# Will this change to a Trainium2 kernel pass its check?

The kernel runs 3 model parts in a row (unet, mamba780, pythia1b) on the 8 cores of one Trainium2 chip. It is written with Tile and Bass and kept as a source tree under src/, which a build step joins into one file. The check builds it, runs it in the instruction-level simulator with the race detector on, and compares the outputs with a reference. The source before the change passes.

## The change

~~~diff
--- a/src/mamba/layer.py
+++ b/src/mamba/layer.py
@@ -14,14 +14,11 @@
     tail.partial(k)
     gather(k.tc, [(a["ma.pays"][:, :, :].bitcast(WORDS), a["ma.pay"][:, :].bitcast(WORDS), "R p n -> S p R n", None)])
     prep.wrap(k)
-    def fill(s, part):
-        if not part:
-            return mix.rest(k, s)
+    tail.finish(k, lambda s, part: rows.partial(k, s, 0, 4) if part else mix.rest(k, s))
+def more_rows(k, s, part):
+    if not part:
         mix.squares(k, s)
-        rows.partial(k, s, 0, 4)
-    tail.finish(k, fill)
-def more_rows(k, s, part):
-    rows.partial(k, s, *((4, 7), (7, 12))[part])
+    rows.partial(k, s, *((4, 6), (6, 12))[part])
 def exchange_rows(k):
     part, parts = (k.arena[n][:, :, :].bitcast(WORDS) for n in ("ma.part", "ma.parts"))
     scatter(k.tc, parts, part.rearrange("p s x -> p (s x)"), "R p (S x) -> S p R x", stream=ROWS)
--- a/src/mamba/mix.py
+++ b/src/mamba/mix.py
@@ -2,6 +2,7 @@
 from src.common.pe import group
 from src.common.pe import turn as turn_tiles
 from src.common.arena import F32
+from src.common.tables import LOGS, preload
 from src.mamba.config import HEADS, IN, POS, SEG, TAIL, VAL
 from src.mamba.plan import G_O, SQUARES
 ALU = mybir.AluOpType
@@ -67,6 +68,7 @@
             s.pe.done(wz, h)
         s.dve.hold(T, faded)
         made.append(heads(k, s, m, False))
+    preload(k, LOGS)
     for m in range(VAL):
         gate(k, s, m, *made[m], cols, gated[m])
     tensors = [a["ma." + n] for n in ("uc", "sg", "y", "y2", "yg", "vd", "fade", "link")]
--- a/src/mamba/project.py
+++ b/src/mamba/project.py
@@ -1,6 +1,7 @@
 from concourse import mybir
 from src.common.pe import group
 from src.common.tables import EXP, SILU, SOFTPLUS, preload
+from src.common.warm import busy
 from src.mamba import decay, mix, plan, prep
 from src.mamba.config import GET, HEADS, IN, POS, PUT, TAIL, TAPS, VAL
 ALU = mybir.AluOpType
@@ -115,6 +116,7 @@
         mix.turn(k, s, 2, soft)
         s.dve.hold(T, max(faded, *s.values))
         made = [mix.heads(k, s, m, True) for m in range(VAL)]
+        busy(k, s, 5)
         for m in range(VAL):
             mix.gate(k, s, m, made[-1][0], made[m][1], slice(POS - TAIL, POS), gated)
         s.dve.owns(up)
--- a/src/mamba/tail.py
+++ b/src/mamba/tail.py
@@ -2,7 +2,7 @@
 from src.common.arena import F32
 from src.common.norm import rsqrt_act
 from src.common.pe import group
-from src.common.tables import LOGS, SILU, preload
+from src.common.tables import SILU, preload
 from src.mamba.config import INNER, POS, TAIL, VAL
 ALU = mybir.AluOpType
 PART, SUM = 3, 4
@@ -31,13 +31,13 @@
     with k.sections.open("ma.finish") as s:
         preload(k, SILU)
         fill(s, 0)
-        preload(k, LOGS)
         s.pe.up(group(T, bank[:, 0:N], ((a["ident"][:, :], pays[:, r, 0:N]) for r in range(8))))
         s.dve.up(V.tensor_reduce(out=tot[:, :], in_=squares(pays[:, :, :]).rearrange("p r c -> p c r"), axis=mybir.AxisListType.X, op=ALU.add))
         s.dve.hold(nc.scalar)
         rsqrt_act(k, s, tot[:, :], tot[:, :], 1.0 / INNER)
         s.act.hold(V)
         s.pe.hold(V)
+        fill(s, 1)
         sums = bank[:, 0:N].rearrange("p (n t) -> p n t", t=TAIL)
         scale = tot[:, 0:TAIL].unsqueeze(1).to_broadcast([128, 12, TAIL])
         mid = a["ma.mid"]
@@ -47,7 +47,6 @@
         s.dve.chain(V)
         s.dve.up(V.tensor_copy(out=xp[:, 12:16, :], in_=xp[:, 0:4, :]))
         s.dve.done(xp)
-        fill(s, 1)
         s.pe.owns(a["ident"])
         s.dve.owns(mid, res)
         s.all_own(pays, tot, bank)
~~~

## Review

The change moves fill calls, the LOGS preload, the squares call and adds busy in src/mamba/project.py. Which tiles and waits does src/mamba/tail.py set around fill?

~~~text
$ cat -n src/mamba/tail.py | sed -n '1,75p'
1	from concourse import mybir
2	from src.common.arena import F32
3	from src.common.norm import rsqrt_act
4	from src.common.pe import group
5	from src.common.tables import LOGS, SILU, preload
6	from src.mamba.config import INNER, POS, TAIL, VAL
7	ALU = mybir.AluOpType
8	PART, SUM = 3, 4
9	N = 12 * TAIL
10	def squares(pay):
11	    return pay.bitcast(F32)[..., N // 2 : N // 2 + TAIL]
12	def partial(k):
13	    nc, a = k.nc, k.arena
14	    T, V, y2, yg, wo, ones, pay = nc.tensor, nc.vector, a["ma.y2"], a["ma.yg"], a["ma.wo"], a["ones"], a["ma.pay"]
15	    bank, last = a.bank[PART], slice(POS - TAIL, POS)
16	    with k.sections.open("ma.partial") as s:
17	        tiles = range(VAL)
18	        group(T, bank[:, N : N + TAIL], ((ones[:, :], y2[:, m, last]) for m in tiles))
19	        for n in range(12):
20	            ins = group(T, bank[:, TAIL * n : TAIL * n + TAIL], ((wo[:, m, 128 * n : 128 * n + 128], yg[:, m, last]) for m in tiles))
21	        s.pe.hold(V, s.pe.up(ins))
22	        s.dve.up(V.tensor_copy(out=pay[:, 0:N], in_=bank[:, 0:N]))
23	        s.dve.up(V.tensor_copy(out=squares(pay[:, :]), in_=bank[:, N : N + TAIL]))
24	        s.dve.done(pay)
25	        s.pe.owns(y2, yg, wo, ones)
26	        s.all_own(bank)
27	def finish(k, fill):
28	    nc, a = k.nc, k.arena
29	    T, V, pays, tot, xp, res = nc.tensor, nc.vector, a["ma.pays"], a["ma.tot"], a["xp"], a["ma.res"]
30	    bank = a.bank[SUM]
31	    with k.sections.open("ma.finish") as s:
32	        preload(k, SILU)
33	        fill(s, 0)
34	        preload(k, LOGS)
35	        s.pe.up(group(T, bank[:, 0:N], ((a["ident"][:, :], pays[:, r, 0:N]) for r in range(8))))
36	        s.dve.up(V.tensor_reduce(out=tot[:, :], in_=squares(pays[:, :, :]).rearrange("p r c -> p c r"), axis=mybir.AxisListType.X, op=ALU.add))
37	        s.dve.hold(nc.scalar)
38	        rsqrt_act(k, s, tot[:, :], tot[:, :], 1.0 / INNER)
39	        s.act.hold(V)
40	        s.pe.hold(V)
41	        sums = bank[:, 0:N].rearrange("p (n t) -> p n t", t=TAIL)
42	        scale = tot[:, 0:TAIL].unsqueeze(1).to_broadcast([128, 12, TAIL])
43	        mid = a["ma.mid"]
44	        s.dve.up(V.tensor_tensor(out=mid[:, :, :], in0=sums, in1=scale, op=ALU.mult))
45	        s.dve.chain(V)
46	        s.dve.up(V.tensor_tensor(out=xp[:, 0:12, :], in0=mid[:, :, :], in1=res[:, :, :], op=ALU.add))
47	        s.dve.chain(V)
48	        s.dve.up(V.tensor_copy(out=xp[:, 12:16, :], in_=xp[:, 0:4, :]))
49	        s.dve.done(xp)
50	        fill(s, 1)
51	        s.pe.owns(a["ident"])
52	        s.dve.owns(mid, res)
53	        s.all_own(pays, tot, bank)
~~~

The diff alone shows fill moved in src/mamba/tail.py. In which order does src/mamba/layer.py call the pieces?

~~~text
$ cat -n src/mamba/layer.py | sed -n '1,70p'
1	from concourse import mybir
2	from src.common.exchange import gather, scatter
3	from src.mamba import mix, prep, project, rows, setup, tail
4	from src.mamba.config import CH, GROUP
5	WORDS = mybir.dt.int32
6	ROWS = "rows"
7	def enter(k):
8	    prep.run(k)
9	    setup.blank(k)
10	def body(k):
11	    project.run(k)
12	def share(k):
13	    a = k.arena
14	    tail.partial(k)
15	    gather(k.tc, [(a["ma.pays"][:, :, :].bitcast(WORDS), a["ma.pay"][:, :].bitcast(WORDS), "R p n -> S p R n", None)])
16	    prep.wrap(k)
17	    def fill(s, part):
18	        if not part:
19	            return mix.rest(k, s)
20	        mix.squares(k, s)
21	        rows.partial(k, s, 0, 4)
22	    tail.finish(k, fill)
23	def more_rows(k, s, part):
24	    rows.partial(k, s, *((4, 7), (7, 12))[part])
25	def exchange_rows(k):
26	    part, parts = (k.arena[n][:, :, :].bitcast(WORDS) for n in ("ma.part", "ma.parts"))
27	    scatter(k.tc, parts, part.rearrange("p s x -> p (s x)"), "R p (S x) -> S p R x", stream=ROWS)
28	def finish_rows(k, s):
29	    rows.finish(k, s, k.vpid)
30	def last(k):
31	    a = k.arena
32	    def part(i):
33	        rows = a[f"ma.y1.{i}"]
34	        return rows[:, :], a[f"ma.y1s{i}"][:, :], lambda r: rows[:, GROUP * r : GROUP * r + GROUP]
35	    return [part(i) for i in range(3)]
36	def store(k, outs):
37	    a, q = k.arena, k.nc.sync
38	    rows = lambda i, cols: outs[1][128 * i : 128 * i + 128, cols]
39	    with k.tc.If(k.pid == 0):
40	        for i in range(3):
41	            q.dma_start(out=rows(i, slice(0, GROUP)), in_=a[f"ma.y1s{i}"][:, :])
42	        for i in range(3):
43	            q.dma_start(out=rows(i, slice(GROUP, CH)), in_=a[f"ma.y1.{i}"][:, GROUP:CH])
~~~

The diff adds a preload in src/mamba/mix.py before the gate loop. What do heads, gate and rest in src/mamba/mix.py read and write, and on which engines?

~~~text
$ cat -n src/mamba/mix.py | sed -n '1,80p'
1	from concourse import mybir
2	from src.common.pe import group
3	from src.common.pe import turn as turn_tiles
4	from src.common.arena import F32
5	from src.mamba.config import HEADS, IN, POS, SEG, TAIL, VAL
6	from src.mamba.plan import G_O, SQUARES
7	ALU = mybir.AluOpType
8	ACT = mybir.ActivationFunctionType
9	TURN, LAST = (2, 3), 6
10	GATE, SUM, SQ = (0, 1), (6, 7, 2), 3
11	REST = POS - TAIL
12	def turn(k, s, m, soft):
13	    nc, a = k.nc, k.arena
14	    T, V, uc, vd, dt, half = nc.tensor, nc.vector, a["ma.uc"], a["ma.vd"], a["ma.dt"], a.half(TURN[m % 2])
15	    s.act.hold(T, soft[m])
16	    if m == 2:
17	        s.dve.hold(T, s.values[0])
18	    s.pe.hold(V, s.pe.up(turn_tiles(T, half, (uc[:, m, 128 * i : 128 * i + 128] for i in range(3)), a["ident"][:, :])))
19	    heads = lambda ap: ap.rearrange("p i (h e) -> p i h e", e=64)
20	    step = dt[:, :, 2 * m : 2 * m + 2].unsqueeze(3).to_broadcast([128, 3, 2, 64])
21	    src = half[:, 0:POS].rearrange("p (i c) -> p i c", i=3)
22	    s.values.append(s.dve.up(V.tensor_tensor(out=heads(vd[:, :, 128 * m : 128 * m + 128]), in0=heads(src), in1=step, op=ALU.mult)))
23	def spans(tail):
24	    return [(SEG[i + 1] - TAIL, SEG[i + 1]) if tail else (SEG[i], SEG[i + 1] - TAIL) for i in range(3)]
25	def fade(k, s, first, last, tail):
26	    a, V = k.arena, k.nc.vector
27	    for lo, hi in spans(tail):
28	        part = a["ma.fade"][:, first:last, lo:hi]
29	        n = s.dve.up(V.tensor_tensor(out=part, in0=part, in1=a["ma.link"][:, lo:hi].unsqueeze(1).to_broadcast([128, last - first, hi - lo]), op=ALU.mult))
30	    return n
31	def heads(k, s, m, tail):
32	    a, T = k.arena, k.nc.tensor
33	    bank, at = (a.bank[LAST], TAIL * m) if tail else (a.bank[SUM[m]], 0)
34	    for b in (0, 1):
35	        head = 2 * m + b
36	        for i, (lo, hi) in enumerate(spans(tail)):
37	            out = bank[64 * b : 64 * b + 64, at : at + TAIL] if tail else bank[64 * b : 64 * b + 64, 128 * i : REST]
38	            ins = T.matmul(out, lhsT=a["ma.vd"][:, i, 64 * head : 64 * head + 64], rhs=a["ma.fade"][:, head, lo:hi], start=i == 0, stop=i == 2)
39	    return s.pe.up(ins), bank[:, at : at + (TAIL if tail else REST)]
40	def gate(k, s, m, summed, sums, cols, gated):
41	    nc, a = k.nc, k.arena
42	    V, A = nc.vector, nc.scalar
43	    uc, sg, y, y2, yg, col = (a["ma." + n] for n in ("uc", "sg", "y", "y2", "yg", "col"))
44	    s.pe.hold(V, summed)
45	    s.dve.up(V.scalar_tensor_tensor(out=y2[:, m, cols], in0=uc[:, m, cols], scalar=a["ma.skip"][:, m : m + 1], in1=sums, op0=ALU.mult, op1=ALU.add))
46	    s.dve.chain(V)
47	    s.act.hold(V, gated)
48	    s.dve.hold(A, s.dve.up(V.tensor_tensor(out=y[:, m, cols], in0=y2[:, m, cols], in1=sg[:, m, cols], op=ALU.mult)))
49	    s.act.up(A.activation(out=y2[:, m, cols], in_=y[:, m, cols], func=ACT.Square))
50	    s.act.up(A.activation(out=yg[:, m, cols], in_=y[:, m, cols], func=ACT.Copy, scale=col[:, G_O + m : G_O + m + 1]))
51	def rest(k, s):
52	    nc, a = k.nc, k.arena
53	    T, A, V, h, wz, sg, R = nc.tensor, nc.scalar, nc.vector, a["ma.h"], a["ma.wz"], a["ma.sg"], a["ma.R"]
54	    scaled, gated, made, cols = [], [], [], slice(0, REST)
55	    def project(m):
56	        if m >= 2:
57	            s.dve.hold(T, scaled[m - 2])
58	        out = a.bank[GATE[m % 2]][:, 0:REST]
59	        s.pe.hold(V, s.pe.up(group(T, out, ((wz[:, c, 128 * m : 128 * m + 128], h[:, c, cols]) for c in range(IN)))))
60	        scaled.append(s.dve.up(V.tensor_tensor(out=sg[:, m, cols], in0=out, in1=R[:, cols], op=ALU.mult)))
61	        s.dve.hold(A, scaled[m])
62	        gated.append(s.act.up(A.activation(out=sg[:, m, cols], in_=sg[:, m, cols], func=ACT.Silu)))
63	    for m in range(VAL):
64	        faded = fade(k, s, 2 * m, 2 * m + 2, False)
65	        project(m)
66	        if m == VAL - 1:
67	            s.pe.done(wz, h)
68	        s.dve.hold(T, faded)
69	        made.append(heads(k, s, m, False))
70	    for m in range(VAL):
71	        gate(k, s, m, *made[m], cols, gated[m])
72	    tensors = [a["ma." + n] for n in ("uc", "sg", "y", "y2", "yg", "vd", "fade", "link")]
73	    s.act.owns(a["ma.col"])
74	    s.dve.owns(R, a["ma.skip"])
75	    for line in (s.pe, s.act, s.dve):
76	        line.owns(*tensors[0:5], *(a.bank[b] for b in SUM))
77	    s.pe.owns(*tensors[5:7], *(a.bank[b] for b in GATE))
78	    s.dve.owns(*tensors[6:8], *(a.bank[b] for b in GATE))
79	def squares(k, s):
80	    a, T, V, acc = k.arena, k.nc.tensor, k.nc.vector, k.arena.bank[SQ]
~~~

In src/mamba/mix.py rest writes y2 and yg in gate with the accumulators in banks 6, 7, 2, and squares uses bank 3. What does squares wait for and declare, in the lines after 79?

~~~text
$ cat -n src/mamba/mix.py | sed -n '79,110p'
79	def squares(k, s):
80	    a, T, V, acc = k.arena, k.nc.tensor, k.nc.vector, k.arena.bank[SQ]
81	    s.act.hold(T)
82	    for i in range(3):
83	        ins = group(T, acc[:, i : i + 1], ((a["ma.y2"][:, m, 128 * i : 128 * i + 128], a["ones"][:, 0:1]) for m in range(VAL)))
84	    s.pe.hold(V, s.pe.up(ins))
85	    out = a["ma.part"][:, :, :].bitcast(F32)[:, :, SQUARES // 2 : SQUARES // 2 + 3]
86	    s.dve.up(V.tensor_copy(out=out, in_=acc[:, 0:3].unsqueeze(1).to_broadcast([128, 8, 3])))
87	    s.pe.owns(a["ma.y2"], a["ones"], acc)
88	    s.dve.owns(a["ma.part"], acc)
~~~

src/mamba/layer.py splits rows.partial by a range of chunks, now 0 to 4, 4 to 6 and 6 to 12. Which banks, tiles and waits does src/mamba/rows.py use for each range?

~~~text
$ cat -n src/mamba/rows.py | sed -n '1,80p'
1	import concourse.bass as bass
2	from concourse import mybir
3	from src.common.arena import F32
4	from src.common.norm import rsqrt
5	from src.common.pe import group
6	from src.mamba.config import EPS, GROUP, INNER, VAL
7	from src.mamba.plan import SQUARES
8	ALU = mybir.AluOpType
9	BANKS = (5, 7)
10	def partial(k, s, first, last):
11	    nc, a = k.nc, k.arena
12	    T, A, yg, wo, part = nc.tensor, nc.scalar, a["ma.yg"], a["ma.wo"], a["ma.part"]
13	    freed = s.rows
14	    for n in range(first, last):
15	        at, (i, n) = len(freed), divmod(n, 4)
16	        bank = a.bank[BANKS[at % 2]]
17	        if at >= 2:
18	            s.act.hold(T, freed[at - 2])
19	        terms = ((yg[:, m, 128 * i : 128 * i + 128], wo[:, m, 384 * n : 384 * n + 384]) for m in range(VAL))
20	        s.pe.hold(A, s.pe.up(group(T, bank[:, 0:384], terms)))
21	        out = part[:, 2 * n : 2 * n + 2, GROUP * i : GROUP * i + GROUP]
22	        freed.append(s.act.up(A.copy(out=out, in_=bank[:, 0:384].rearrange("p (s c) -> p s c", c=GROUP))))
23	        s.act.owns(bank)
24	        s.pe.owns(bank)
25	    s.pe.owns(yg, wo)
26	    s.act.owns(part)
27	def finish(k, s, pid):
28	    nc, a = k.nc, k.arena
29	    V, tot, parts, half, total = nc.vector, a["ma.rms"], a["ma.parts"], a["ma.half"], a["ma.total"]
30	    up = s.dve.up
31	    squares = parts[:, :, :].bitcast(F32)[:, :, SQUARES // 2 : SQUARES // 2 + 3].rearrange("p r c -> p c r")
32	    up(V.tensor_reduce(out=tot[:, :], in_=squares, axis=mybir.AxisListType.X, op=ALU.add))
33	    s.dve.hold(nc.gpsimd)
34	    rsqrt(k, s, tot[:, :], tot[:, :], EPS, 1.0 / INNER)
35	    up(V.tensor_tensor(out=half[:, :, :], in0=parts[:, 0:4, 0:SQUARES], in1=parts[:, 4:8, 0:SQUARES], op=ALU.add))
36	    s.dve.chain(V)
37	    up(V.tensor_tensor(out=half[:, 0:2, :], in0=half[:, 0:2, :], in1=half[:, 2:4, :], op=ALU.add))
38	    s.dve.chain(V)
39	    up(V.tensor_tensor(out=total[:, :], in0=half[:, 0, :], in1=half[:, 1, :], op=ALU.add))
40	    s.dve.chain(V)
41	    s.pool.hold(V)
42	    for i in range(3):
43	        y0 = a[f"y0.{i}"]
44	        up(V.scalar_tensor_tensor(
45	            out=a[f"ma.y1s{i}"][:, :], in0=total[:, GROUP * i : GROUP * i + GROUP], scalar=tot[:, i : i + 1], in1=y0[:, bass.ds(pid * GROUP, GROUP)], op0=ALU.mult, op1=ALU.add))
46	        s.dve.done(a[f"ma.y1s{i}"])
47	        s.dve.owns(y0)
48	    s.dve.owns(tot, parts, half, total)
49	    s.pool.owns(tot)
~~~

The diff imports busy from src/common/warm.py, a file not shown so far. Which bank, operands, waits and ownership does busy set?

~~~text
$ cat -n src/common/warm.py | sed -n '1,60p'
1	def warm(k, name, count, bank=7):
2	    with k.sections.open(name) as s:
3	        busy(k, s, count, bank)
4	def busy(k, s, count, bank=7):
5	    a, T = k.arena, k.nc.tensor
6	    for _ in range(count):
7	        ins = T.matmul(a.bank[bank][:, :], lhsT=a["ident"][:, :], rhs=a["blank"][:, :], start=True, stop=True)
8	    s.pe.up(ins)
9	    s.pe.owns(a["ident"], a["blank"], a.bank[bank])
~~~

The diff places busy between heads and gate in src/mamba/project.py. What stands around that point, and which engines and banks are held by the section there?

~~~text
$ cat -n src/mamba/project.py | sed -n '60,139p'
60	            return soften_gates
61	        def links():
62	            s.act.hold(T, soft[GET])
63	            b0, b1 = a.bank[4], a.bank[5]
64	            s.act.hold(T, spent[-1])
65	            for i, out in enumerate((b0[:, 0:POS], b1[:, 0:256], b1[:, 256:384])):
66	                ins = T.matmul(out, lhsT=uc[:, PUT, 128 * i : 128 * i + 128], rhs=uc[:, GET, 128 * i : POS], start=True, stop=True)
67	            s.pe.hold(A, s.pe.up(ins))
68	            s.act.up(A.copy(out=link[:, 0:384], in_=b0[:, 0:384]))
69	            s.act.up(A.copy(out=link[:, 384:768], in_=b1[:, 0:384]))
70	            return s.act.n
71	        def spread(m):
72	            for head in (2 * m, 2 * m + 1):
73	                decay.spread(k, s, head, ready, spent)
74	        turned = {}
75	        preload(k, SOFTPLUS)
76	        projected = decay.project(k, s)
77	        matmuls(wu, 128 * PUT)
78	        keep = prep.scale(k, s)
79	        ready = decay.steps(k, s, projected)
80	        preload(k, EXP)
81	        summed = decay.sums(k, s, ready)
82	        matmuls(wu, 128 * GET)
83	        keep()
84	        scale(x[:, 0, :])
85	        ready = decay.turn(k, s, summed)
86	        spread(0)
87	        convolve(PUT, True)
88	        scale(x[:, 1, :])
89	        matmuls(wu, 0)
90	        convolve(GET, True)
91	        spread(1)
92	        matmuls(wu, 128)
93	        convolve(0)
94	        spread(2)
95	        matmuls(wu, 256)
96	        s.pe.done(wu)
97	        scale(up[:, 0, 3 : 3 + POS])
98	        scale(up[:, 1, 3 : 3 + POS])
99	        preload(k, SILU)
100	        soften(PUT)
101	        soften(GET)
102	        soften_gates = gates()
103	        linked = links()
104	        convolve_pe(1, a.bank[3])
105	        soften(0)
106	        soften(1)
107	        s.act.hold(T, linked)
108	        convolve_pe(2, a.bank[5])
109	        mix.turn(k, s, 0, soft)
110	        soften(2)
111	        mix.turn(k, s, 1, soft)
112	        gated = soften_gates()
113	        s.act.hold(V, linked)
114	        faded = mix.fade(k, s, 0, HEADS, True)
115	        mix.turn(k, s, 2, soft)
116	        s.dve.hold(T, max(faded, *s.values))
117	        made = [mix.heads(k, s, m, True) for m in range(VAL)]
118	        for m in range(VAL):
119	            mix.gate(k, s, m, made[-1][0], made[m][1], slice(POS - TAIL, POS), gated)
120	        s.dve.owns(up)
121	        s.pe.owns(diag, up, wz, h, a["ma.wdt"], a["ones"], a["ones32"], a["upto"], a["eye"], a["sel"], a["mask"], a["ident"])
122	        s.act.owns(col)
123	        s.dve.owns(a["ma.na"], a["ma.per"], a["ma.rs"], a["ma.skip"], a["eye"], R, x, link, col)
124	        s.act.owns(link)
125	        s.all_own(acc, uc, sg, fade, *(a["ma." + n] for n in ("dt", "dta", "d3", "dg", "nrun", "R3", "r3", "vd", "y", "y2", "yg")), *a.bank)
~~~

The printed lines did not show where section methods live. Which files of src define sections.open, hold, chain, owns, done, up and all_own, and the preload function?

~~~text
$ grep -rnE 'def (open|hold|chain|owns|done|up|all_own|preload|group|turn|rsqrt_act|busy|gather|scatter)\b|^class ' src
src/mamba/mix.py:12:def turn(k, s, m, soft):
src/mamba/decay.py:49:def turn(k, s, ready):
src/pythia/load.py:22:def up(k, ins):
src/common/norm.py:13:def rsqrt_act(k, s, out, src, scale):
src/common/warm.py:4:def busy(k, s, count, bank=7):
src/common/kit.py:5:class Kit:
src/common/arena.py:26:class Arena:
src/common/stream.py:3:class Stream:
src/common/stream.py:21:    def group(self, name, rows, queue=None):
src/common/tables.py:3:def preload(k, name):
src/common/order.py:6:class Count:
src/common/order.py:9:    def up(self, ins, by=1):
src/common/order.py:13:    def hold(self, engine, n=None):
src/common/order.py:17:    def owns(self, *tensors):
src/common/order.py:19:    def done(self, *tensors):
src/common/order.py:21:    def chain(self, engine):
src/common/order.py:23:class Section:
src/common/order.py:29:    def all_own(self, *tensors):
src/common/order.py:33:class Sections:
src/common/order.py:38:    def open(self, name):
src/common/columns.py:1:def turn(k, name, rows, count, cols, bank):
src/common/exchange.py:6:def gather(tc, *parts, stream=None, many=False):
src/common/exchange.py:19:def scatter(tc, dst, src, pattern, stream=None):
src/common/pe.py:1:def group(T, out, terms, first=True, last=True):
src/common/pe.py:6:def turn(T, half, tiles, ident, width=128, at=0):
src/unet/norm.py:9:class Rows:
src/unet/norm.py:12:    def turn(self, i):
src/unet/norm.py:109:        def turn(i, j):
src/unet/attend.py:39:        def turn(u):
src/unet/qkv.py:9:class Heads:
src/build.py:43:class Module:
~~~

The grep places Count, Section and Sections in src/common/order.py. What does each of hold, up, owns, done and chain emit, and do sections insert waits inside themselves?

~~~text
$ cat -n src/common/order.py | sed -n '1,80p'
1	from contextlib import contextmanager
2	SETS = 6
3	LINES = ("pe", "act", "dve", "pool", "aux")
4	def views(tensors):
5	    return [t[:] for t in {t.name: t for t in tensors}.values()]
6	class Count:
7	    def __init__(self, tc, name):
8	        self.sem, self.n, self.tensors, self.early = tc.alloc_semaphore(name), 0, [], {}
9	    def up(self, ins, by=1):
10	        ins.then_inc(self.sem, by)
11	        self.n += by
12	        return self.n
13	    def hold(self, engine, n=None):
14	        n = self.n if n is None else n
15	        if n > 0:
16	            engine.wait_ge(self.sem, n)
17	    def owns(self, *tensors):
18	        self.tensors += tensors
19	    def done(self, *tensors):
20	        self.early.setdefault(self.n, []).extend(tensors)
21	    def chain(self, engine):
22	        self.hold(engine)
23	class Section:
24	    def __init__(self, counts):
25	        for c in counts:
26	            c.n, c.tensors, c.early = 0, [], {}
27	        self.pe, self.act, self.dve, self.pool, self.aux = counts
28	        self.rows, self.values, self.sums = [], [], []
29	    def all_own(self, *tensors):
30	        for c in (self.pe, self.act, self.dve, self.pool, self.aux):
31	            if c.n:
32	                c.owns(*tensors)
33	class Sections:
34	    def __init__(self, tc):
35	        self.tc, self.turn = tc, 0
36	        self.sets = [[Count(tc, f"{line}{i}") for line in LINES] for i in range(SETS)]
37	    @contextmanager
38	    def open(self, name):
39	        counts = self.sets[self.turn % SETS]
40	        self.turn += 1
41	        done, s, nc = {}, Section(counts), self.tc.nc
42	        with self.tc.tile_critical(name=name, done=done):
43	            yield s
44	            for c, engine in zip(counts, (nc.tensor, nc.scalar, nc.vector, nc.gpsimd)):
45	                if c.n in c.early and c.tensors:
46	                    c.hold(engine)
47	                    c.up(engine.nop())
48	            for c in counts:
49	                for n, tensors in sorted({**c.early, **({c.n: c.early.get(c.n, []) + c.tensors} if c.n else {})}.items()):
50	                    done[(c.sem, n)] = views(tensors)
~~~

The grep places rsqrt_act in src/common/norm.py at line 13, between rest and the moved fill. Does it put any wait on the tensor engine?

~~~text
$ cat -n src/common/norm.py | sed -n '1,45p'
1	from concourse import mybir
2	ALU = mybir.AluOpType
3	ACT = mybir.ActivationFunctionType
4	def rsqrt(k, s, out, src, eps, scale=None):
5	    P = k.nc.gpsimd
6	    n, w = out.shape[0], out.free_size()
7	    first, op = (0.0, ALU.max) if scale is None else (scale, ALU.mult)
8	    s.pool.up(P.tensor_scalar(out=out, in0=src, scalar1=first, scalar2=eps, op0=op, op1=ALU.add))
9	    s.pool.chain(P)
10	    power = k.arena["power"]
11	    s.pool.owns(power)
12	    return s.pool.up(P.tensor_tensor(out=out, in0=out, in1=power[0:n, 0:w], op=ALU.pow))
13	def rsqrt_act(k, s, out, src, scale):
14	    A, eps = k.nc.scalar, k.arena["eps5"]
15	    s.act.up(A.activation(out=out, in_=src, func=ACT.Ln, bias=eps[0 : out.shape[0], :], scale=scale))
16	    s.act.chain(A)
17	    s.act.owns(eps)
18	    return s.act.up(A.activation(out=out, in_=out, func=ACT.Exp, scale=-0.5))
~~~

src/common/order.py emits explicit waits, and rsqrt_act puts none on the tensor engine. Open: busy on bank 7, the moved partial on yg and bank 7. Which banks does src/mamba/decay.py use?

~~~text
$ cat -n src/mamba/decay.py | sed -n '1,80p'
1	from concourse import mybir
2	from src.common.pe import group
3	from src.common.pe import turn as turn_tiles
4	from src.mamba.config import IN, POS, SEG
5	ALU = mybir.AluOpType
6	ACT = mybir.ActivationFunctionType
7	DT, COL, ROW = 2, 3, 2
8	PAIRS = ((4, 5), (6, 7))
9	def project(k, s):
10	    a, T = k.arena, k.nc.tensor
11	    for i in range(3):
12	        ins = group(T, a.bank[DT][:, 6 * i : 6 * i + 6], ((a["ma.h"][:, c, 128 * i : 128 * i + 128], a["ma.wdt"][:, c, :]) for c in range(IN)))
13	    return s.pe.up(ins)
14	def steps(k, s, projected):
15	    nc, a = k.nc, k.arena
16	    V, dt, dta = nc.vector, a["ma.dt"], a["ma.dta"]
17	    bank, flat = a.bank[DT], dt[:, :, :].rearrange("p i h -> p (i h)")
18	    s.pe.hold(V, projected)
19	    for i in range(3):
20	        s.dve.up(V.scalar_tensor_tensor(out=dt[:, i, :], in0=bank[:, 6 * i : 6 * i + 6], scalar=a["ma.rs"][:, i : i + 1], in1=a["ma.per"][:, 12:18], op0=ALU.mult, op1=ALU.add))
21	    s.dve.hold(nc.scalar)
22	    s.act.hold(V, s.act.up(nc.scalar.activation(out=flat, in_=flat, func=ACT.Softplus)))
23	    rate, d3 = a["ma.na"][:, :].unsqueeze(1).to_broadcast([128, 3, 6]), a["ma.d3"]
24	    s.dve.up(V.tensor_tensor(out=dta[:, :, :], in0=dt[:, :, :], in1=rate, op=ALU.mult))
25	    s.dve.chain(V)
26	    return split(k, s, lambda term: d3[:, :, 6 * term : 6 * term + 6], dta[:, :, :])
27	def split(k, s, out, rest):
28	    V = k.nc.vector
29	    for term in range(3):
30	        ready = s.dve.up(V.tensor_copy(out=out(term), in_=rest))
31	        s.dve.chain(V)
32	        if term < 2:
33	            s.dve.up(V.tensor_tensor(out=rest, in0=rest, in1=out(term), op=ALU.subtract))
34	            s.dve.chain(V)
35	    return ready
36	def sums(k, s, ready):
37	    nc, a = k.nc, k.arena
38	    T, V, d3, upto, nrun, col, run = nc.tensor, nc.vector, a["ma.d3"], a["upto"], a["ma.nrun"], a.bank[COL], a["ma.dta"]
39	    flat = lambda t: t[:, :, :].rearrange("p i h -> p (i h)")
40	    s.dve.hold(T, ready)
41	    for i in range(3):
42	        terms = ((upto if r == i else a["ones"], d3[:, r, 6 * term : 6 * term + 6]) for r in range(i + 1) for term in range(3))
43	        ins = group(T, col[:, 6 * i : 6 * i + 6], ((lhs[:, :], rhs) for lhs, rhs in terms))
44	    s.pe.hold(V, s.pe.up(ins))
45	    s.dve.up(V.tensor_copy(out=flat(run), in_=col[:, 0:18]))
46	    s.dve.up(V.tensor_scalar_mul(flat(nrun), col[:, 0:18], -1.0))
47	    s.dve.chain(V)
48	    return split(k, s, lambda term: a["ma.r3"][:, :, 32 * term : 32 * term + 6], run[:, :, :])
49	def turn(k, s, ready):
50	    nc, a = k.nc, k.arena
51	    half = a.half(ROW)
52	    s.dve.hold(nc.tensor, ready)
53	    s.pe.hold(nc.vector, s.pe.up(turn_tiles(nc.tensor, half, (a["ma.r3"][:, i, :] for i in range(3)), a["ident"][:, :])))
54	    return s.dve.up(nc.vector.tensor_copy(out=a["ma.R3"][:, :], in_=half[0:96, 0:POS]))
55	def spread(k, s, h, ready, spent):
56	    nc, a = k.nc, k.arena
57	    T, A, R3, sel = nc.tensor, nc.scalar, a["ma.R3"], a["sel"]
58	    s.dve.hold(T, ready)
59	    if h >= 2:
60	        s.act.hold(T, spent[h - 2])
61	    banks = [a.bank[b] for b in PAIRS[h % 2]]
62	    marks = []
63	    for i in range(3):
64	        n, out = POS - 128 * i, banks[0][:, 0:POS] if i == 0 else banks[1][:, 256 * (i - 1) : 256 * (i - 1) + POS - 128 * i]
65	        T.matmul(out, lhsT=sel[:, h, :], rhs=R3[:, 128 * i : POS], start=True, stop=False)
66	        ins = T.matmul(out[:, 0:128], lhsT=a["ident"][:, :], rhs=a["mask"][:, :], start=False, stop=True)
67	        if i != 1:
68	            marks.append(s.pe.up(ins))
69	    for i in range(3):
70	        s.pe.hold(A, marks[min(i, 1)])
71	        src = banks[0][:, 0:POS] if i == 0 else banks[1][:, 256 * (i - 1) : 256 * (i - 1) + POS - 128 * i]
72	        n = s.act.up(A.activation(out=a["ma.fade"][:, h, SEG[i] : SEG[i + 1]], in_=src, func=ACT.Exp, bias=a["ma.nrun"][:, i, h : h + 1], scale=1.0))
73	    spent.append(n)
~~~

decay.py line 60 with links line 64 makes the PE wait for the last ACT reader of bank 7 before busy. Nothing read makes the PE wait between rest and the moved partial. Does the check report the race on yg or bank 7 in ma.finish?

## Verdict

1. The change moves squares out of ma.finish into more_rows, runs rows.partial 0 to 4 before the final scaling, moves the LOGS preload and adds busy on bank 7.
2. busy: decay.spread uses banks 6 and 7 for odd heads; ACT reads them. links (project.py 64) holds the PE for spent[-1], the last head, before busy.
3. yg: in rest, gate (mix.py 50) writes yg on ACT. Before, squares began with s.act.hold(T) (mix.py 81), so the PE waited for all of ACT's gates before rows.partial read yg. Now between heads and rows.partial the PE runs the identity group alone; the holds in tail.py 37, 39 and 40 are on ACT and DVE, and rows.py 17 holds the PE from its third chunk on. Chunk 0 reads yg unordered with ACT.
4. bank 7: heads m = 1 put its sums there and DVE reads them in gate (mix.py 45). Chunk 1 writes bank 7 on the PE; the old hold on ACT covered this through the hold of ACT on DVE (line 48). That is lost too.
5. Weightiest: step 3, a race between PE reads and ACT writes.

Forecast: data race.

## The check

~~~text
tile_stack_unet_mamba780_pythia1b.py: 45 modules, 1951 lines
E   concourse.bass_interp.WorkerRaceCondition: Worker process crashed during simulation: 1 (exit code 1), 2 (exit code 1), 3 (exit code 1), 4 (exit code 1), 5 (exit code 1), 6 (exit code 1), 7 (exit code 1), 8 (exit code 1)
E   Worker 1 raised bass_rust.RaceCondition: Single-core race (core 0)
E   READ(timed_kernel/ma_yg_229) without proper synchronization with prior op WRITE(timed_kernel/ma_yg_229) which is Activation instruction #113, but this READ is only synchronized with Activation instructions through #108.
E   Prior Instruction I-2635 : ACT Activation out=[dt.bfloat16@timed_kernel/ma_yg_229_set:[[1152, 128], [1, 360]]] in=[dt.bfloat16@timed_kernel/ma_y_227_set:[[1152, 128], [1, 360]], 0, dt.float32@timed_kernel/ma_col_210_set+12:[[35, 128], [1, 1]], 0] func=ActivationFunctionType.Copy  update:S[act3]++1 layer=timed_kernel
E   Current Instruction I-2667 :  PE Matmult wait:S[pe1]>=14 out=[dt.float32@bank5_set:[[512, 128], [1, 384]]] in=[dt.bfloat16@timed_kernel/ma_wo_208_set:[[4608, 128], [1, 384]], dt.bfloat16@timed_kernel/ma_yg_229_set:[[1152, 128], [1, 128]]] start_tensor_calc=True stop_tensor_calc=False tile_size=(128, 128) tile_position=(0, 0)  layer=timed_kernel
E   Prior WRITE AP: PhysicalAccessPattern(ap=[[1152, 128], [1, 360]], offset=0, dtype=dt.bfloat16, dynamic_ap_info=None, memref='timed_kernel/ma_yg_229', memsetref='timed_kernel/ma_yg_229_set', shape_register=None, bass_ap=None)
E   Current READ AP: PhysicalAccessPattern(ap=[[1152, 128], [1, 128]], offset=0, dtype=dt.bfloat16, dynamic_ap_info=None, memref='timed_kernel/ma_yg_229', memsetref='timed_kernel/ma_yg_229_set', shape_register=None, bass_ap=None)
E   Shadow view of prior WRITE:1829
E   Shadow view of current READ:1858
E   Prior Instruction Traceback:
E     File "test_sim_stack_unet_mamba780_pythia1b.py", line 1161, in test_tile_stack_unet_mamba780_pythia1b
E       _rtest()
E     File "test_sim_stack_unet_mamba780_pythia1b.py", line 867, in test_tile_stack_unet_mamba780_pythia1b
E       _ret = tile_stack_unet_mamba780_pythia1b_kernel(tc, ins, outs)
E     File "src/main.py:16, in tile_stack_unet_mamba780_pythia1b_kernel
E       schedule__run(tc, ins, outs)
E     File "src/schedule.py:70, in schedule__run
E       mamba_layer__share(k)
E     File "src/mamba/layer.py:17, in mamba_layer__share
E       mamba_tail__finish(k, lambda s, part: mamba_rows__partial(k, s, 0, 4) if part else mamba_mix__rest(k, s))
E     File "src/mamba/tail.py:33, in mamba_tail__finish
E       fill(s, 0)
E     File "src/mamba/layer.py:17, in <lambda>
E       mamba_tail__finish(k, lambda s, part: mamba_rows__partial(k, s, 0, 4) if part else mamba_mix__rest(k, s))
E     File "src/mamba/mix.py:73, in mamba_mix__rest
E       mamba_mix__gate(k, s, m, *made[m], cols, gated[m])
E     File "src/mamba/mix.py:51, in mamba_mix__gate
E       s.act.up(A.activation(out=yg[:, m, cols], in_=y[:, m, cols], func=mamba_mix__ACT.Copy, scale=col[:, mamba_plan__G_O + m : mamba_plan__G_O + m + 1]))
E   Current Instruction Traceback:
E     File "test_sim_stack_unet_mamba780_pythia1b.py", line 1161, in test_tile_stack_unet_mamba780_pythia1b
E       _rtest()
E     File "test_sim_stack_unet_mamba780_pythia1b.py", line 867, in test_tile_stack_unet_mamba780_pythia1b
E       _ret = tile_stack_unet_mamba780_pythia1b_kernel(tc, ins, outs)
E     File "src/main.py:16, in tile_stack_unet_mamba780_pythia1b_kernel
E       schedule__run(tc, ins, outs)
E     File "src/schedule.py:70, in schedule__run
E       mamba_layer__share(k)
E     File "src/mamba/layer.py:17, in mamba_layer__share
E       mamba_tail__finish(k, lambda s, part: mamba_rows__partial(k, s, 0, 4) if part else mamba_mix__rest(k, s))
E     File "src/mamba/tail.py:40, in mamba_tail__finish
...
E     File "src/common/pe.py:4, in common_pe__group
E       ins = T.matmul(out, lhsT=lhs, rhs=rhs, start=first and n == 0, stop=last and n == len(terms) - 1)
E   caused by RuntimeError: in instruction I-2667: OpDebugInfo(OpDebugInfoData { op_name: None, tensorizer_id: None, filename: Some("tile_stack_unet_mamba780_pythia1b.py"), lineno: Some(270), bass_funcname: Some("common_pe__group"), kernel_name: Some("test_tile_stack_unet_mamba780_pythia1b:timed_kernel"), 
E   (The other workers' errors are in this exception's `raised`, and on stderr.)
1 failed
~~~

## Finding the cause

The message names PE Matmult I-2667 reading yg with ACT instructions known only through #108, while the Copy of gate is #113. The same change moves reads of y2 to more_rows. Where does src/pythia/plan.py place the py tensors in zone u?

~~~text
$ cat -n src/pythia/plan.py | sed -n '1,40p'
1	from src.common.arena import BF16, F32
2	from src.pythia.config import B, DOWN, HEAD, IN, PART, PAST, UP
3	VECTORS = (("g_a", IN), ("b_a", IN), ("g_m", IN), ("b_m", IN), ("b_o", IN), ("b_down", IN), ("b_up", UP), ("b_q", PART), ("b_k", PART), ("b_v", PART))
4	ROWS = sum(n for _, n in VECTORS)
5	def at(name):
6	    first = 0
7	    for n, rows in VECTORS:
8	        if n == name:
9	            return first, first + rows
10	        first += rows
11	def weights(a):
12	    a.pack("w3", 0, *((f"py.{n}", [128, IN, HEAD], BF16) for n in ("wq", "wk", "wv")), ("py.wo", [128, PART, 2048], BF16))
13	    a.pack("kv", 0, ("py.keys", [128, PART, B, PAST], BF16), ("py.v", [128, B, HEAD], BF16))
14	    a.pack("w3", 0, *((f"py.raw{i}", [128, B // 2, HEAD], BF16) for i in (0, 1)))
15	    a.pack("u", 0, ("py.wup", [128, IN, 1024], BF16))
16	    a.pack("w1", 0, *((f"py.wdown{i}", [128, DOWN[i + 1] - DOWN[i], 2048], BF16) for i in range(3)))
17	    a.pack(
18	        "vec", 3200,
19	        ("py.rows", [ROWS, 128], BF16), ("py.col", [128, ROWS], F32), ("py.turn", [128, 2], BF16), ("py.bq", [128, PART], F32),
20	    )
21	def place(a):
22	    small = [128, PART, B]
23	    a.pack(
24	        "u", 59456,
25	        ("py.x2", [128, 12, B], BF16), ("py.mean", [128, B], F32), ("py.var", [128, B], F32), ("py.c", [128, IN, B], F32), ("py.cm", [128, IN, B], F32),
26	        ("py.ha", [128, IN, B], BF16), ("py.hm", [128, IN, B], BF16), ("py.q", small, BF16), ("py.k", small, BF16), ("py.vn", small, F32), ("py.kq", small, F32),
27	        ("py.sT", [128, B], F32), ("py.nm", [B, 1], F32), ("py.tot", [B, 1], F32), ("py.e", [B, PAST + 1], F32), ("py.p", [B, PAST + 1], BF16),
28	        ("py.pT", [128, B], BF16), ("py.dg", [B, B], BF16), ("py.t", small, F32), ("py.mix", small, BF16), ("py.pre", [128, UP, B], F32), ("py.hid", [128, UP, B], BF16),
29	        ("py.xb", [128, IN, B], F32), ("py.part", [128, IN, B], BF16), ("py.y", [128, IN, B], BF16),
30	    )
31	    a.pack("u", 43232, ("py.all", [128, 8, IN * B], BF16))
32	    a.pack("kv", 0, ("py.rowsout", [B, 2048], BF16))
~~~

Which bytes does receive in src/pythia/setup.py write?

~~~text
$ cat -n src/pythia/setup.py | sed -n '1,60p'
1	from concourse import mybir
2	from src.common import columns
3	from src.pythia.config import PART, SCALE
4	from src.pythia.plan import ROWS, at
5	ALU = mybir.AluOpType
6	KEYS = (5, 6, 7)
7	def receive(k):
8	    with k.sections.open("py.receive") as s:
9	        s.pool.up(k.nc.gpsimd.memset(k.arena["py.all"][:, :, :], 0.0))
10	        s.pool.owns(k.arena["py.all"])
11	def blank(k):
12	    with k.sections.open("py.blank") as s:
13	        turn = k.arena["py.turn"]
14	        s.pool.up(k.nc.gpsimd.memset(turn[:, 0:1], 1.0))
15	        s.pool.up(k.nc.gpsimd.memset(turn[:, 1:2], 0.0))
16	        s.pool.owns(turn)
17	def vectors(k, bank):
18	    nc, a = k.nc, k.arena
19	    columns.turn(k, "py.columns", a["py.rows"], ROWS, a["py.col"], bank)
20	    V, turn, rope, swap, angle = nc.vector, a["py.turn"], a["rope"], a["swap"], a["angle"]
21	    q0, q1 = at("b_q")
22	    with k.sections.open("py.rope") as s:
23	        up = s.dve.up
24	        up(V.tensor_scalar_mul(a["py.bq"][:, :], a["py.col"][:, q0:q1], SCALE))
25	        up(V.tensor_copy(out=angle[:, :], in_=turn[:, :]))
26	        s.dve.chain(V)
27	        up(V.tensor_scalar_mul(angle[32:64, 1:2], angle[32:64, 1:2], -1.0))
28	        s.dve.chain(V)
29	        up(V.tensor_scalar_mul(rope[:, :], swap[:, :], angle[:, 1:2]))
30	        s.dve.chain(V)
31	        up(V.scalar_tensor_tensor(out=rope[:, :], in0=a["ident"][:, :], scalar=angle[:, 0:1], in1=rope[:, :], op0=ALU.mult, op1=ALU.add))
32	        s.dve.owns(a["py.bq"], a["py.col"], turn, rope, swap, angle, a["ident"])
33	def turn_keys(k, part):
34	    nc, a = k.nc, k.arena
35	    T, A, V, raw, keys = nc.tensor, nc.scalar, nc.vector, a[f"py.raw{part}"], a["py.keys"]
36	    with k.sections.open(f"py.keys{part}") as s:
37	        for n, bank in enumerate(KEYS):
38	            g, half = 3 * part + n, a.half(bank)
39	            for t in range(PART):
40	                for b in range(4):
41	                    at = 128 * (4 * t + b)
42	                    ins = T.transpose(out=half[:, at : at + 128], in_=raw[:, 4 * n + b, 128 * t : 128 * t + 128], identity=a["ident"][:, :])
43	            line, e, copy = (s.dve, V, V.tensor_copy) if n == 1 else (s.act, A, A.copy)
44	            s.pe.hold(e, s.pe.up(ins))
45	            line.up(copy(out=keys[:, :, 4 * g : 4 * g + 4, :], in_=half[:, :].rearrange("p (t b s) -> p t b s", t=PART, b=4)))
46	            line.owns(a.bank[bank])
47	        s.pe.owns(raw, a["ident"], *(a.bank[b] for b in KEYS))
48	        for line in (s.act, s.dve):
49	            line.owns(keys)
~~~

Offsets in src/mamba/plan.py rest on named sizes. What are POS, VAL, IN, MINE and TAIL?

~~~text
$ grep -rnE '^[A-Z, ]+ = ' src
src/main.py:2:ALL = ("core_a", "core_b", "hbm")
src/mamba/mix.py:8:ALU = mybir.AluOpType
src/mamba/mix.py:9:ACT = mybir.ActivationFunctionType
src/mamba/mix.py:10:TURN, LAST = (2, 3), 6
src/mamba/mix.py:11:GATE, SUM, SQ = (0, 1), (6, 7, 2), 3
src/mamba/mix.py:12:REST = POS - TAIL
src/mamba/mix.py:43:    V, A = nc.vector, nc.scalar
src/mamba/config.py:1:POS, CH, INNER = 384, 1536, 3072
src/mamba/config.py:2:TILES = POS // 128
src/mamba/config.py:3:IN = CH // 128
src/mamba/config.py:4:HEADS, HEAD = 6, 64
src/mamba/config.py:5:MINE = HEADS * HEAD
src/mamba/config.py:6:VAL = MINE // 128
src/mamba/config.py:7:PUT, GET = VAL, VAL + 1
src/mamba/config.py:8:TAPS = 4
src/mamba/config.py:9:EPS = 1e-5
src/mamba/config.py:10:TAIL = 24
src/mamba/config.py:11:SEG = (0, 384, 640, 768)
src/mamba/config.py:12:GROUP = CH // 8
src/mamba/tail.py:7:ALU = mybir.AluOpType
src/mamba/tail.py:8:PART, SUM = 3, 4
src/mamba/tail.py:9:N = 12 * TAIL
src/mamba/layer.py:5:WORDS = mybir.dt.int32
src/mamba/layer.py:6:ROWS = "rows"
src/mamba/decay.py:5:ALU = mybir.AluOpType
src/mamba/decay.py:6:ACT = mybir.ActivationFunctionType
src/mamba/decay.py:7:DT, COL, ROW = 2, 3, 2
src/mamba/decay.py:8:PAIRS = ((4, 5), (6, 7))
src/mamba/decay.py:28:    V = k.nc.vector
src/mamba/project.py:7:ALU = mybir.AluOpType
src/mamba/project.py:8:ACT = mybir.ActivationFunctionType
src/mamba/project.py:9:PROJ = (0, 1)
src/mamba/project.py:10:SLOT = {PUT: 1, GET: 2, 0: 0}
src/mamba/setup.py:5:ACT = mybir.ActivationFunctionType
src/mamba/rows.py:8:ALU = mybir.AluOpType
src/mamba/rows.py:9:BANKS = (5, 7)
src/mamba/plan.py:3:ROWS = 35
src/mamba/plan.py:4:SQUARES = 3 * GROUP
src/mamba/prep.py:6:ALU = mybir.AluOpType
src/mamba/prep.py:7:ACT = mybir.ActivationFunctionType
(121 lines in all)
~~~

The plan starts the py tensors at 59456 and the memset of receive fills py.all from 43232; y2 starts at 71200 (59680 + 9216 + 2304). The listing showed the mamba sizes, not pythia's B and IN, so the py end is likely, not shown. Does a PE hold on the ACT count taken after fill(s, 0) cure the race?

The message names PE Matmult I-2667, the first matmul of rows.partial, reading ma.yg after waits that cover ACT only through #108; the unordered writer is I-2635, ACT instruction #113, the Copy in gate (mix.py) called by rest. The change took squares out of this fill, and with it the s.act.hold(T) that kept the PE behind the gates. The holds left in finish are on ACT and DVE, and rows.partial holds the PE from its third chunk on. The same wait ordered the PE write of bank 7 after the DVE read of the sums in gate, since ACT waits for DVE before each Copy. The PE needs the ACT count as it stands after fill(s, 0), before Ln and Exp of rsqrt_act raise it.

~~~diff
--- a/src/mamba/tail.py
+++ b/src/mamba/tail.py
@@ -31,12 +31,14 @@
     with k.sections.open("ma.finish") as s:
         preload(k, SILU)
         fill(s, 0)
+        gated = s.act.n
         s.pe.up(group(T, bank[:, 0:N], ((a["ident"][:, :], pays[:, r, 0:N]) for r in range(8))))
         s.dve.up(V.tensor_reduce(out=tot[:, :], in_=squares(pays[:, :, :]).rearrange("p r c -> p c r"), axis=mybir.AxisListType.X, op=ALU.add))
         s.dve.hold(nc.scalar)
         rsqrt_act(k, s, tot[:, :], tot[:, :], 1.0 / INNER)
         s.act.hold(V)
         s.pe.hold(V)
+        s.act.hold(T, gated)
         fill(s, 1)
         sums = bank[:, 0:N].rearrange("p (n t) -> p n t", t=TAIL)
         scale = tot[:, 0:TAIL].unsqueeze(1).to_broadcast([128, 12, TAIL])
~~~

The race on ma.yg should go, and bank 7 is ordered by the same wait. The moved squares reads y2 from byte 71200 of zone u, and the py tensors, likely ending near 71040, miss it. The kernel likely passes.

~~~text
tile_stack_unet_mamba780_pythia1b.py: 45 modules, 1953 lines
Relative error of output 0 in the simulator: 3.826e-03
Relative error of output 1 in the simulator: 5.786e-03
Relative error of output 2 in the simulator: 6.755e-03
1 passed
~~~

The fix was run again with one part left out at a time (lines of the changed kernel):
- src/mamba/tail.py:34: needed; without it: E   NameError: name 'gated' is not defined
- src/mamba/tail.py:40: needed; without it: E   concourse.bass_interp.WorkerRaceCondition: Worker process crashed during simulation: 2 (exit code 1), 3 (exit code 1), 4 (exit code 1), 6 (exit code 1), 8 (exit code 1)

## Why

In ma.finish, gate (src/mamba/mix.py) writes ma.yg on ACT, and rows.partial (src/mamba/rows.py) reads it on the PE. Before the change, squares stood between them and opened with s.act.hold(T); the change moved squares and its hold to more_rows. The check raised RaceCondition: the PE Matmult I-2667 read ma.yg synchronized with ACT through #108, while the Copy that wrote it was #113. With s.act.hold(T, gated) before fill(s, 1) in src/mamba/tail.py the kernel passed. The runs do not isolate the order on bank 7. In the source before the change and in the version that passed, a PE hold on the ACT count stands between gate's writes of ma.yg and rows.partial's reads in ma.finish; the changed kernel had none there and raced.

Read before the verdict: src/mamba/tail.py:1-75, src/mamba/layer.py:1-70, src/mamba/mix.py:1-80, src/mamba/mix.py:79-110, src/mamba/rows.py:1-80, src/common/warm.py:1-60, src/mamba/project.py:60-139, src/common/order.py:1-80, src/common/norm.py:1-45, src/mamba/decay.py:1-80.
